# Will this change to a Trainium2 kernel pass its check?

The kernel runs 3 model parts in a row (internlm, longf, tinymoe) on the 8 cores of one Trainium2 chip. It is written with Tile and Bass and kept as a source tree under src/, which a build step joins into one file. The check builds it, runs it in the instruction-level simulator with the race detector on, and compares the outputs with a reference. The source before the change passes.

## The change

~~~diff
--- a/src/internlm/deliver.py
+++ b/src/internlm/deliver.py
@@ -31,6 +31,7 @@
     g, t, s = k.nc.gpsimd, k.t, k.s
     g.wait_ge(s.nv, 2)
     g.wait_ge(s.y0c, 1)
+    g.wait_ge(s.x5r, EIGHT * 3)
     for arm in g.switch_core_id(n=IDS):
         i, first = tile_of(rank(arm)), FIRST * (tile_of(rank(arm)) - 1)
         for lo, at, n in columns_of(rank(arm)):
--- a/src/schedule.py
+++ b/src/schedule.py
@@ -107,7 +107,6 @@
         attend.weigh_dve(k, u + 1)
         attend.mixed_dve(k, u)
     project.products_dve(k, 4)
-    project.sums(k, 4, k.nc.vector)
     attend.max_dve(k, 6)
     attend.max_dve(k, 7)
     attend.mixed_dve(k, 5)
@@ -131,6 +130,7 @@
     project.sums(k, 2, k.nc.gpsimd)
     gather.pool(k, 1)
     project.sums(k, 3, k.nc.gpsimd)
+    project.sums(k, 4, k.nc.gpsimd)
     gather.pool(k, 2)
     gather.pool(k, 3)
     gather.pool(k, 4)
@@ -219,6 +219,7 @@
 def mlp_sp(k):
     lplan.load_down(k)
     mplan.load_pieces(k, 2, 5)
+    enter.sent_sp(k)
 def mlp_pe(k):
     gates.pe(k)
     output.begin_pe(k, 1)
--- a/src/tinymoe/enter.py
+++ b/src/tinymoe/enter.py
@@ -1,5 +1,5 @@
 from src.common.exchange import send
-from src.common.routes import IDS, order, rank, to_any
+from src.common.routes import CORES, EIGHT, IDS, order, rank, to_any
 from src.common.stream import RING
 from src.common.types import ACT, ALU
 from src.tinymoe.config import CHUNKS, HALF, LOAD_GAIN, ROWS, SOURCES
@@ -36,6 +36,12 @@
     dve.wait_ge(k.s.hp, 1)
     rows = k.bank[7][:, 0 : ROWS * CHUNKS].rearrange("p (c t) -> p c t", c=CHUNKS)
     dve.tensor_tensor(t.hown, rows, t.gm.unsqueeze(2).to_broadcast([128, CHUNKS, ROWS]), ALU.mult).then_inc(k.s.hw, 1)
+def sent_sp(k):
+    for arm in k.nc.sync.switch_core_id(n=IDS):
+        if rank(arm) < SOURCES:
+            k.nc.sync.wait_ge(k.s.x5s, EIGHT * CORES)
+        else:
+            k.nc.sync.wait_ge(k.s.yb, 1)
 def pool(k):
     g, t, s = k.nc.gpsimd, k.t, k.s
     g.wait_ge(s.hw, 1)
--- a/src/tinymoe/plan.py
+++ b/src/tinymoe/plan.py
@@ -1,9 +1,8 @@
 from src.common import stream
 from src.common.arena import R1, R2, R4, SLOTS
-from src.common.routes import EIGHT
 from src.common.types import BF, F32
 from src.internlm.config import TILES
-from src.tinymoe.config import BIG_PIECES, CHUNKS, LOAD_GATES, PIECES, SOURCES, WIDTH
+from src.tinymoe.config import BIG_PIECES, CHUNKS, LOAD_GATES, PIECES, WIDTH
 PLACES = {
     "h": (R1 + 41600, (128, 3, 12, 32), BF), "y2": (R2 + 28288, (96, 1536), BF), "part": (R2 + 3712, (96, 1536), F32),
     "sg": (R2 + 19072, (128, 2, 4, 96), F32), "hid3": (R2 + 12928, (128, 2, 4, 96), BF), "s1": (R2 + 35200, (96, 4, 192), F32),
@@ -26,9 +25,8 @@
         return [(s.oo, 3), (s.up, 1)]
     if j == 4:
         return [(s.zz, 1)]
-    entered = [(s.x5r, EIGHT * SOURCES)]
     if j < 9:
-        return [(s.lo, 1), (s.up, 3), (s.dn, 2), *entered]
+        return [(s.oo, 3), (s.lo, 1), (s.up, 3), (s.dn, 2)]
     return [(s.mg, 1), (s.mu, 1), (s.mg, 2), (s.mu, 2), (s.dw, 1), (s.mg, 3)][j - 9 : j - 8]
 def load_small(k):
     stream.small(k.nc, k.ring, LOAD_GATES, [(k.t.gt, k.ins["tinymoe_gates"][:]), (k.t.gm, k.ins["tinymoe_g_m"].rearrange("(p c) -> p c", c=CHUNKS))])
@@ -38,7 +36,10 @@
         dst, src = getattr(k.t, f"piece{j}"), k.ins["tinymoe_w_" + kind][e]
         if kind == "down":
             src = src.rearrange("(f p) n -> p f n", p=128)
-            parts = [(dst[:, :, lo : lo + 512], src[:, :, lo : lo + 512]) for lo in range(0, WIDTH, 512)]
+            if j < EARLY:
+                parts = [(dst[:, :, lo : lo + 512], src[:, :, lo : lo + 512]) for lo in range(0, WIDTH, 512)]
+            else:
+                parts = [(dst[:, f], src[:, f]) for f in (slice(0, 2), slice(2, 3), slice(3, 4))]
         else:
             src = src.rearrange("(p c) n -> p c n", c=CHUNKS)
             of = lambda ap, c: ap.rearrange("p (a b) n -> p b a n", b=3)[:, c] if j < EARLY else ap[:, 4 * c : 4 * c + 4]
~~~

## Review

The diff moves project.sums for tile 4 from the vector engine to gpsimd, adds enter.sent_sp in mlp_sp, and drops the x5r wait from the piece loads. This look follows from the first two hunks in src/schedule.py: what stands before and after each changed line on its engine?

~~~text
$ cat -n src/schedule.py | sed -n '85,164p'
85	    attend.exp_act(k, 9)
86	    attend.turned_act(k, 8)
87	    attend.turned_act(k, 9)
88	def attention_dve(k):
89	    for i in range(2):
90	        for b in range(2):
91	            turn.dve(k, i, b)
92	    project.products_dve(k, 0)
93	    turn.dve(k, 2, 0)
94	    turn.dve(k, 2, 1)
95	    for i in range(2, 5):
96	        u = 2 * (i - 2)
97	        project.products_dve(k, i - 1)
98	        if u:
99	            attend.mixed_dve(k, u - 1)
100	        attend.max_dve(k, u)
101	        attend.max_dve(k, u + 1)
102	        if i < 4:
103	            turn.dve(k, i + 1, 0)
104	        attend.weigh_dve(k, u)
105	        if i < 4:
106	            turn.dve(k, i + 1, 1)
107	        attend.weigh_dve(k, u + 1)
108	        attend.mixed_dve(k, u)
109	    project.products_dve(k, 4)
110	    project.sums(k, 4, k.nc.vector)
111	    attend.max_dve(k, 6)
112	    attend.max_dve(k, 7)
113	    attend.mixed_dve(k, 5)
114	    attend.weigh_dve(k, 6)
115	    attend.weigh_dve(k, 7)
116	    attend.mixed_dve(k, 6)
117	    attend.max_dve(k, 8)
118	    attend.max_dve(k, 9)
119	    attend.mixed_dve(k, 7)
120	    attend.weigh_dve(k, 8)
121	    attend.weigh_dve(k, 9)
122	    attend.mixed_dve(k, 8)
123	    attend.mixed_dve(k, 9)
124	    deliver.clear_dve(k)
125	    output.dve(k, 0)
126	def attention_pool(k):
127	    consts.pool(k)
128	    project.sums(k, 0, k.nc.gpsimd)
129	    project.sums(k, 1, k.nc.gpsimd)
130	    gather.pool(k, 0)
131	    project.sums(k, 2, k.nc.gpsimd)
132	    gather.pool(k, 1)
133	    project.sums(k, 3, k.nc.gpsimd)
134	    gather.pool(k, 2)
135	    gather.pool(k, 3)
136	    gather.pool(k, 4)
137	    deliver.credit_pool(k)
138	    handover.pool(k)
139	    gather.sent_pool(k)
140	def longf_pe(k):
141	    warm.pe(k, 20, 6)
142	    for n in range(2):
143	        lproject.pe(k, n)
144	    for u in range(10, 14):
145	        lattend.scores_pe(k, u)
146	    for u in UNITS:
147	        lattend.turn_pe(k, u)
148	        if u > 10:
149	            lattend.mix_pe(k, u - 1)
150	        if u + 4 in UNITS:
151	            lattend.scores_pe(k, u + 4)
152	    lattend.mix_pe(k, 15)
153	def longf_act(k):
154	    for n in range(2):
155	        lproject.act(k, n)
156	    lattend.exp_act(k, 10)
157	    lattend.exp_act(k, 11)
158	    for u in UNITS:
159	        if u + 2 in UNITS:
160	            lattend.exp_act(k, u + 2)
161	        lattend.turned_act(k, u)
162	def longf_dve(k):
163	    lproject.bias_dve(k)
164	    for n in range(2):
~~~

Those lines showed that gpsimd runs gather.pool(k, 1), project.sums(k, 3), gather.pool(k, 2) in that order, with sums(k, 4) on vector at line 110. They did not show mlp_sp. This look follows from the third hunk of src/schedule.py: what stands ahead of sent_sp on the queue?

~~~text
$ cat -n src/schedule.py | sed -n '165,244p'
165	        lproject.dve(k, n)
166	    lattend.max_dve(k, 10)
167	    lattend.max_dve(k, 11)
168	    for u in UNITS:
169	        lattend.weigh_dve(k, u)
170	        if u + 2 in UNITS:
171	            lattend.max_dve(k, u + 2)
172	        if u > 10:
173	            lattend.mixed_dve(k, u - 1)
174	    lattend.mixed_dve(k, 15)
175	def longf_pool(k):
176	    handover.sent_pool(k)
177	    handover.halo_pool(k)
178	    deliver.pool(k)
179	    scatter.pool(k)
180	def longf_sp(k):
181	    lplan.load_up(k)
182	    mplan.load_pieces(k, 1, 2)
183	def longf_pe(k):
184	    warm.pe(k, 14, 6)
185	    for n in range(2):
186	        lproject.pe(k, n)
187	    for u in (10, 11, 12):
188	        lattend.scores_pe(k, u)
189	    lattend.turn_pe(k, 10)
190	    lattend.turn_pe(k, 11)
191	    lattend.mix_pe(k, 10)
192	    lattend.scores_pe(k, 13)
193	    lattend.turn_pe(k, 12)
194	    lattend.mix_pe(k, 11)
195	    lattend.scores_pe(k, 14)
196	    lattend.scores_pe(k, 15)
197	    lattend.mix_pe(k, 12)
198	    lattend.turn_pe(k, 13)
199	    for u in (14, 15):
200	        lattend.turn_pe(k, u)
201	        lattend.mix_pe(k, u - 1)
202	    lattend.mix_pe(k, 15)
203	def longf_act(k):
204	    for n in range(2):
205	        lproject.act(k, n)
206	    for step, u in zip("xxtxttxxtxtt", (10, 11, 10, 12, 11, 12, 13, 14, 13, 15, 14, 15)):
207	        (lattend.exp_act if step == "x" else lattend.turned_act)(k, u)
208	def longf_dve(k):
209	    lproject.bias_dve(k)
210	    for n in range(2):
211	        lproject.dve(k, n)
212	    steps = {"m": lattend.max_dve, "w": lattend.weigh_dve, "o": lattend.mixed_dve}
213	    for step, u in zip("mmwmwowommwomwowoo", (10, 11, 10, 12, 11, 10, 12, 11, 13, 14, 13, 12, 15, 14, 13, 15, 14, 15)):
214	        steps[step](k, u)
215	def longf_pool(k):
216	    handover.sent_pool(k)
217	    handover.halo_pool(k)
218	    scatter.pool(k)
219	def mlp_sp(k):
220	    lplan.load_down(k)
221	    mplan.load_pieces(k, 2, 5)
222	def mlp_pe(k):
223	    gates.pe(k)
224	    output.begin_pe(k, 1)
225	    for b in (3, 4, 5):
226	        output.block_pe(k, 1, b)
227	    loutput.pe(k)
228	    output.begin_pe(k, 2)
229	    output.block_pe(k, 2, 6)
230	    loutput.pair_pe(k)
231	    output.block_pe(k, 2, 7)
232	    warm.pe(k, 3, 6)
233	    mlp.turn_pe(k)
234	    warm.pe(k, 14, 6)
235	    for q in range(3):
236	        mlp.up_pe(k, q)
237	    for tile in range(2):
238	        for q in range(3):
239	            mlp.down_pe(k, tile, q)
240	    deliver.pe(k)
241	    warm.pe(k, 16, 5)
242	    finish.pe(k)
243	    warm.pe(k, 8, 5)
244	    enter.pair_pe(k)
~~~

The enter.py hunk adds waits on x5s and yb, and the plan.py hunk drops the wait on x5r for pieces 5 to 8, adds one on oo and keeps lo, up and dn. This look follows from those names in the diff: which lines of src/ increment, wait on or clear x5r, x5s, yb, nv, y0c, oo and hw?

~~~text
$ grep -rnE '\b(x5r|x5s|yb|nv|y0c|oo|hp|hw)\b' src
src/tinymoe/down.py:12:            pe.wait_ge(s.nv, 2)
src/tinymoe/experts.py:11:        pe.wait_ge(s.x5r, EIGHT * SOURCES)
src/tinymoe/experts.py:13:        pe.wait_ge(s.nv, 2)
src/tinymoe/reduce.py:42:            g.wait_ge(s.x5s, EIGHT * CORES)
src/tinymoe/layer.py:24:    recv, sent = tc.alloc_semaphore("x5r", fresh=True), tc.alloc_semaphore("x5s")
src/tinymoe/plan.py:15:LOCAL = "gp gq rq xs hp hw mg mu sl sb hd dw yy pd pa su zy2".split()
src/tinymoe/plan.py:16:REMOTE = ["x5r", "x6r", "x7r"]
src/tinymoe/plan.py:17:SENT = ["x5s", "x6s", "x7s"]
src/tinymoe/plan.py:26:        return [(s.oo, 3), (s.up, 1)]
src/tinymoe/plan.py:29:    entered = [(s.x5r, EIGHT * SOURCES)]
src/tinymoe/enter.py:7:    k.nc.scalar.wait_ge(k.s.yb, 1)
src/tinymoe/enter.py:11:    k.nc.tensor.wait_ge(k.s.yb, 1)
src/tinymoe/enter.py:32:    last.then_inc(k.s.hp, 1)
src/tinymoe/enter.py:36:    dve.wait_ge(k.s.hp, 1)
src/tinymoe/enter.py:38:    dve.tensor_tensor(t.hown, rows, t.gm.unsqueeze(2).to_broadcast([128, CHUNKS, ROWS]), ALU.mult).then_inc(k.s.hw, 1)
src/tinymoe/enter.py:41:    g.wait_ge(s.hw, 1)
src/tinymoe/enter.py:44:            send(g, to_any(arm, peer), t.h[:, rank(arm)], t.hown, s.x5r, s.x5s)
src/internlm/output.py:31:        last.then_inc(k.s.oo, 1)
src/internlm/output.py:34:    dve.wait_ge(k.s.oo, n + 1)
src/internlm/plan.py:17:LOCAL = "idl con sq tx xe acc rp ra ve kt ke sc mx ex rc nm pt te pv me oo ys nt nv zy".split()
src/internlm/plan.py:18:REMOTE = ["x1r0", "x1r1", "y0c", "y0r"]
src/internlm/deliver.py:13:            signal(g, arm, peer, s.y0c, s.y0cs)
src/internlm/deliver.py:29:        a.copy(dst[:, 384:1024], src[:, 384:1024]).then_inc(s.nv, 1)
src/internlm/deliver.py:32:    g.wait_ge(s.nv, 2)
src/internlm/deliver.py:33:    g.wait_ge(s.y0c, 1)
src/longf/plan.py:18:LOCAL = "bb lk lq ld la lo st pr rs ct xb xf xt xv up ge dn dc dd zz yb zy1".split()
src/longf/finish.py:21:    layernorm.scale_dve(k, 1, 2, t.y1b, t.vec[:, 3]).then_inc(s.yb, 1)
src/longf/finish.py:26:    g.wait_ge(k.s.yb, 1)
~~~

Lines 215 to 218 show that the later longf_pool leaves deliver.pool out, and mlp_sp ends with load_pieces(k, 2, 5), so sent_sp follows those pieces. Writers of y0r stayed unshown. This look follows from deliver.pool and sent_sp: where are deliver.pool and enter.pool called, and what follows mlp_sp on its queue?

~~~text
$ cat -n src/schedule.py | sed -n '245,324p'
245	    warm.pe(k, 3, 5)
246	    enter.pick_pe(k)
247	    warm.pe(k, 14, 5)
248	def mlp_act(k):
249	    loutput.act(k)
250	    k.nc.scalar.preload_act_table_set("gelu_apprx_tanh_and_others")
251	    for q in range(3):
252	        mlp.gelu_act(k, q)
253	    k.nc.scalar.preload_act_table_set("natural_log_exp_and_others")
254	    parts.copy_act(k)
255	    deliver.act(k)
256	    finish.act(k)
257	    enter.squares_act(k)
258	    enter.rms_act(k)
259	def mlp_dve(k):
260	    gates.diagonal_dve(k)
261	    gates.dve(k)
262	    output.dve(k, 1)
263	    loutput.dve(k)
264	    mlp.turned_dve(k)
265	    output.dve(k, 2)
266	    loutput.rest_dve(k)
267	    parts.copy_dve(k)
268	    parts.add_dve(k)
269	    finish.dve(k)
270	    enter.scale_dve(k)
271	    enter.gain_dve(k)
272	def mlp_pool(k):
273	    mlp.share_pool(k)
274	    parts.pool(k, 0)
275	    parts.pool(k, 1)
276	    enter.pool(k)
277	def experts_sp(k):
278	    mplan.load_pieces(k, 5, 15)
279	def experts_pe(k):
280	    for e in range(5):
281	        experts.pe(k, "gate", e)
282	        experts.pe(k, "up", e)
283	        if e:
284	            down.pe(k, e - 1)
285	    down.pe(k, 4)
286	def experts_act(k):
287	    k.nc.scalar.preload_act_table_set("silu_and_others")
288	    for e in range(5):
289	        experts.silu_act(k, e)
290	    reduce.copy_act(k, 1)
291	def experts_dve(k):
292	    for e in range(5):
293	        experts.hidden_dve(k, e)
294	    reduce.copy_dve(k, 0)
295	    reduce.copy_dve(k, 2)
296	    reduce.add_dve(k)
297	def experts_pool(k):
298	    deliver.pool(k)
299	    finish.clear_pool(k)
300	    finish.pool(k)
301	    reduce.clear_pool(k)
302	    finish.arrived_pool(k)
303	    reduce.scatter_pool(k)
304	    reduce.finish_pool(k)
305	ATTENTION = (consts.act, attention_sp, attention_pool, attention_pe, attention_act, attention_dve)
306	LONGF = (longf_sp, longf_pool, longf_pe, longf_act, longf_dve)
307	ARRIVAL = (deliver.arrived_sp,)
308	MLP = (mlp_sp, mlp_pool, mlp_pe, mlp_act, mlp_dve)
309	EXPERTS = (experts_sp, experts_pool, experts_pe, experts_act, experts_dve)
~~~

The grep listed x5r with its send at enter.py line 44 and a wait at experts.py line 11. This look follows from the deliver.py hunk, which adds an x5r wait to deliver.pool: what does deliver.pool read and send, and what does credit_pool and clear_dve do?

~~~text
$ cat -n src/internlm/deliver.py | sed -n '1,60p'
1	from src.common.exchange import send, signal
2	from src.common.routes import CORES, EIGHT, IDS, order, rank, to_any
3	from src.internlm.config import BLOCKS, FIRST, GROUP, UNITS, columns_of, tile_of
4	def clear_dve(k):
5	    dve, s = k.nc.vector, k.s
6	    dve.wait_ge(s.pv, UNITS)
7	    dve.memset(k.t.y0, 0.0).then_inc(s.zy, 1)
8	def credit_pool(k):
9	    g, s = k.nc.gpsimd, k.s
10	    g.wait_ge(s.zy, 1)
11	    for arm in g.switch_core_id(n=IDS):
12	        for peer in order(0) if rank(arm) == 0 else ():
13	            signal(g, arm, peer, s.y0c, s.y0cs)
14	def pe(k):
15	    pe, t, s = k.nc.tensor, k.t, k.s
16	    pe.wait_ge(s.ys, 4)
17	    pe.wait_ge(s.ge, 2)
18	    for src, bank, n in ((t.yT, 2, 128), (t.yT0, 3, FIRST)):
19	        for b in range(BLOCKS):
20	            last = pe.transpose(k.bank16[bank][0:n, 128 * b : 128 * b + 128], src[:, b], t.ident)
21	        last.then_inc(s.nt, 1)
22	def act(k):
23	    a, t, s = k.nc.scalar, k.t, k.s
24	    a.wait_ge(s.x1s, 8 * GROUP * (8 + 2 * 4))
25	    for n, (dst, bank, rows) in enumerate(((t.yn, 2, 128), (t.yn0, 3, FIRST))):
26	        a.wait_ge(s.nt, n + 1)
27	        src = k.bank16[bank][0:rows]
28	        a.copy(dst[:, 0:384].rearrange("t (q b) -> t b q", b=3), src[:, 0:384].rearrange("t (b q) -> t b q", b=3))
29	        a.copy(dst[:, 384:1024], src[:, 384:1024]).then_inc(s.nv, 1)
30	def pool(k):
31	    g, t, s = k.nc.gpsimd, k.t, k.s
32	    g.wait_ge(s.nv, 2)
33	    g.wait_ge(s.y0c, 1)
34	    for arm in g.switch_core_id(n=IDS):
35	        i, first = tile_of(rank(arm)), FIRST * (tile_of(rank(arm)) - 1)
36	        for lo, at, n in columns_of(rank(arm)):
37	            send(g, to_any(arm, 0), t.y0[:, i, lo : lo + n], t.yn[:, at : at + n], s.y0r, s.y0s)
38	            send(g, to_any(arm, 0), t.y0[first : first + FIRST, 0, lo : lo + n], t.yn0[:, at : at + n], s.y0r, s.y0s)
39	def arrived_sp(k):
40	    sp, s = k.nc.sync, k.s
41	    sp.wait_ge(s.y0s, EIGHT * 4)
42	    for arm in sp.switch_core_id(n=IDS):
43	        if rank(arm) == 0:
44	            sp.wait_ge(s.y0cs, CORES)
45	            sp.wait_ge(s.y0r, EIGHT * CORES * 4)
46	    sp.clobber_nop([sp.lower_ap(k.t.y0)])
47	    sp.nop().then_inc(s.y0d, 1)
~~~

The grep showed x5s counted by the send at enter.py line 44 and yb raised once at longf/finish.py line 21. This look follows from the enter.py hunk: which cores send?

~~~text
$ cat -n src/tinymoe/enter.py | sed -n '1,50p'
1	from src.common.exchange import send
2	from src.common.routes import IDS, order, rank, to_any
3	from src.common.stream import RING
4	from src.common.types import ACT, ALU
5	from src.tinymoe.config import CHUNKS, HALF, LOAD_GAIN, ROWS, SOURCES
6	def squares_act(k):
7	    k.nc.scalar.wait_ge(k.s.yb, 1)
8	    k.nc.scalar.activation(k.t.xn, k.t.y1b, ACT.Square, accum_out=k.t.ln[:, 4:5]).then_inc(k.s.rq, 1)
9	def pair_pe(k):
10	    k.nc.tensor.wait_ge(k.s.rq, 1)
11	    k.nc.tensor.wait_ge(k.s.yb, 1)
12	    k.nc.tensor.matmul(k.bank[4][:, 388:389], k.t.pair, k.t.ln[:, 4:5], start=True, stop=True).then_inc(k.s.rq, 1)
13	def rms_act(k):
14	    a, t, rq = k.nc.scalar, k.t, k.s.rq
15	    a.wait_ge(rq, 2)
16	    a.activation(t.ln[:, 5:6], k.bank[4][:, 388:389], ACT.Ln, scale=1.0 / HALF, bias=t.eps6).then_inc(rq, 1)
17	    a.wait_ge(rq, 3)
18	    a.activation(t.ln[:, 6:7], t.ln[:, 5:6], ACT.Exp, scale=-0.5).then_inc(rq, 1)
19	def scale_dve(k):
20	    k.nc.vector.wait_ge(k.s.rq, 4)
21	    k.nc.vector.tensor_scalar(k.t.xn, k.t.y1b, k.t.ln[:, 6:7], None, ALU.mult).then_inc(k.s.xs, 1)
22	def pick_pe(k):
23	    pe, t = k.nc.tensor, k.t
24	    pe.wait_ge(k.s.dd, 1)
25	    pe.wait_ge(k.s.xs, 1)
26	    columns = t.xn.rearrange("r (q c) -> r c q", c=CHUNKS)
27	    for c in range(CHUNKS):
28	        for copy in range(2):
29	            for h in range(2):
30	                out = k.bank[7][64 * copy + 32 * h : 64 * copy + 32 * h + 32, ROWS * c : ROWS * c + ROWS]
31	                last = pe.matmul(out, columns[:, c], t.pick[:, ROWS * h : ROWS * h + ROWS], start=True, stop=True, skip_group_check=True)
32	    last.then_inc(k.s.hp, 1)
33	def gain_dve(k):
34	    dve, t = k.nc.vector, k.t
35	    dve.wait_ge(k.ring[LOAD_GAIN % RING], 16 * (LOAD_GAIN // RING + 1))
36	    dve.wait_ge(k.s.hp, 1)
37	    rows = k.bank[7][:, 0 : ROWS * CHUNKS].rearrange("p (c t) -> p c t", c=CHUNKS)
38	    dve.tensor_tensor(t.hown, rows, t.gm.unsqueeze(2).to_broadcast([128, CHUNKS, ROWS]), ALU.mult).then_inc(k.s.hw, 1)
39	def pool(k):
40	    g, t, s = k.nc.gpsimd, k.t, k.s
41	    g.wait_ge(s.hw, 1)
42	    for arm in g.switch_core_id(n=IDS):
43	        for peer in order(rank(arm)) if rank(arm) < SOURCES else ():
44	            send(g, to_any(arm, peer), t.h[:, rank(arm)], t.hown, s.x5r, s.x5s)
~~~

The grep showed two lines of the pieces' gates, plan.py lines 26 and 29. This look follows from the plan.py hunk, which drops x5r and adds oo and keeps lo, up and dn for pieces 5 to 8: where does each piece lie in SLOTS?

~~~text
$ cat -n src/tinymoe/plan.py | sed -n '1,70p'
1	from src.common import stream
2	from src.common.arena import R1, R2, R4, SLOTS
3	from src.common.routes import EIGHT
4	from src.common.types import BF, F32
5	from src.internlm.config import TILES
6	from src.tinymoe.config import BIG_PIECES, CHUNKS, LOAD_GATES, PIECES, SOURCES, WIDTH
7	PLACES = {
8	    "h": (R1 + 41600, (128, 3, 12, 32), BF), "y2": (R2 + 28288, (96, 1536), BF), "part": (R2 + 3712, (96, 1536), F32),
9	    "sg": (R2 + 19072, (128, 2, 4, 96), F32), "hid3": (R2 + 12928, (128, 2, 4, 96), BF), "s1": (R2 + 35200, (96, 4, 192), F32),
10	    "got": (R4, (96, 8, 192), F32), "gm": (R4 + 6400, (128, 12), BF), "gt": (R4 + 6432, (96, 5), BF),
11	    "gtf": (R4 + 6464, (96, 5), F32), "gb": (R4 + 6496, (128, 5, 96), F32), "xn": (R4 + 8416, (128, 384), BF), "hown": (R4 + 9184, (128, 12, 32), BF),
12	    "tb": (R4 + 9952, (96, 192), BF), "diag": (R2 + 3712, (96, 5, 96), BF),
13	    **{f"piece{j}": (SLOTS[j % len(SLOTS)], (128, 4, 1536) if kind == "down" else (128, 12, 512), BF) for j, (kind, _) in enumerate(PIECES)},
14	}
15	LOCAL = "gp gq rq xs hp hw mg mu sl sb hd dw yy pd pa su zy2".split()
16	REMOTE = ["x5r", "x6r", "x7r"]
17	SENT = ["x5s", "x6s", "x7s"]
18	EARLY = 5
19	def room(k, j):
20	    s = k.s
21	    if j == 0:
22	        return [(s.tx, 2 * TILES), (s.sq, 3 * TILES), (s.acc, TILES)]
23	    if j == 1:
24	        return [(s.lk, 2), (s.lq, 2)]
25	    if j < 4:
26	        return [(s.oo, 3), (s.up, 1)]
27	    if j == 4:
28	        return [(s.zz, 1)]
29	    entered = [(s.x5r, EIGHT * SOURCES)]
30	    if j < 9:
31	        return [(s.lo, 1), (s.up, 3), (s.dn, 2), *entered]
32	    return [(s.mg, 1), (s.mu, 1), (s.mg, 2), (s.mu, 2), (s.dw, 1), (s.mg, 3)][j - 9 : j - 8]
33	def load_small(k):
34	    stream.small(k.nc, k.ring, LOAD_GATES, [(k.t.gt, k.ins["tinymoe_gates"][:]), (k.t.gm, k.ins["tinymoe_g_m"].rearrange("(p c) -> p c", c=CHUNKS))])
35	def load_pieces(k, lo, hi):
36	    for j in range(lo, hi):
37	        kind, e = PIECES[j]
38	        dst, src = getattr(k.t, f"piece{j}"), k.ins["tinymoe_w_" + kind][e]
39	        if kind == "down":
40	            src = src.rearrange("(f p) n -> p f n", p=128)
41	            parts = [(dst[:, :, lo : lo + 512], src[:, :, lo : lo + 512]) for lo in range(0, WIDTH, 512)]
42	        else:
43	            src = src.rearrange("(p c) n -> p c n", c=CHUNKS)
44	            of = lambda ap, c: ap.rearrange("p (a b) n -> p b a n", b=3)[:, c] if j < EARLY else ap[:, 4 * c : 4 * c + 4]
45	            parts = [(of(dst, c), of(src, c)) for c in range(3)]
46	        stream.large(k.nc, k.big, BIG_PIECES[j], [(parts, room(k, j))])
~~~

plan.py line 13 puts pieces into SLOTS by j modulo its length, and lines 29 to 31 gated pieces 5 to 8 on x5r; the bytes stayed unshown. Open hazards are slot overlap, the down split at line 41, the sums move, and queue order. This look follows from SLOTS and R1 to R4: what lies in those bytes?

~~~text
$ grep -rnE '\bR[0-9]\b.*[(+=]|SLOTS|BIG_PIECES =|PIECES =|SOURCES =|EIGHT =|CORES =' src
src/tinymoe/config.py:11:PIECES = [("gate", 0), ("up", 0), ("gate", 1), ("up", 1), ("down", 0), ("gate", 2), ("up", 2), ("down", 1),
src/tinymoe/config.py:13:BIG_PIECES = (5, 7, *range(9, 22))
src/tinymoe/plan.py:2:from src.common.arena import R1, R2, R4, SLOTS
src/tinymoe/plan.py:8:    "h": (R1 + 41600, (128, 3, 12, 32), BF), "y2": (R2 + 28288, (96, 1536), BF), "part": (R2 + 3712, (96, 1536), F32),
src/tinymoe/plan.py:9:    "sg": (R2 + 19072, (128, 2, 4, 96), F32), "hid3": (R2 + 12928, (128, 2, 4, 96), BF), "s1": (R2 + 35200, (96, 4, 192), F32),
src/tinymoe/plan.py:10:    "got": (R4, (96, 8, 192), F32), "gm": (R4 + 6400, (128, 12), BF), "gt": (R4 + 6432, (96, 5), BF),
src/tinymoe/plan.py:11:    "gtf": (R4 + 6464, (96, 5), F32), "gb": (R4 + 6496, (128, 5, 96), F32), "xn": (R4 + 8416, (128, 384), BF), "hown": (R4 + 9184, (128, 12, 32), BF),
src/tinymoe/plan.py:12:    "tb": (R4 + 9952, (96, 192), BF), "diag": (R2 + 3712, (96, 5, 96), BF),
src/tinymoe/plan.py:13:    **{f"piece{j}": (SLOTS[j % len(SLOTS)], (128, 4, 1536) if kind == "down" else (128, 12, 512), BF) for j, (kind, _) in enumerate(PIECES)},
src/main.py:7:EIGHT = ("core_a", "core_b", "hbm")
src/internlm/plan.py:7:    "gain": (R1, (128, 16), BF), "cs": (R1 + 32, (128, 2, 5, 64), BF), "ssq": (R1 + 1312, (128, 8), F32), "rms": (R1 + 1344, (128, 8), F32),
src/internlm/plan.py:8:    "lnv": (R1 + 1376, (128, 8), F32), "stat": (R1 + 1408, (128, 16, 4), F32), "rot": (R1 + 1664, (128, 2, 4, 3, 64), F32),
src/internlm/plan.py:9:    "qk": (R1 + 7808, (128, 2, 3, 128), BF), "qkT": (R1 + 9344, (128, 3, 640), BF), "v": (R1 + 13184, (128, 5, 128), BF), "hT": (R1 + 14464, (128, 2, 16, 128), BF),
src/internlm/plan.py:10:    "p": (R1 + 22656, (128, 2, 640), BF), "pn": (R1 + 25216, (128, 2, 640), BF), "pT": (R1 + 27776, (128, 2, 640), BF),
src/internlm/plan.py:11:    "mine": (R1 + 30336, (128, 5, 256), BF), "xo": (R1 + 32896, (128, 1024), BF), "xo0": (R1 + 34944, (32, 1024), BF),
src/internlm/plan.py:12:    "yT": (R1 + 36992, (128, 8, 128), BF), "yT0": (R1 + 39040, (128, 8, 32), BF), "yn": (R1 + 39552, (128, 1024), BF), "yn0": (R1 + 30336, (32, 1024), BF),
src/internlm/plan.py:13:    "junk": (R4, (128, 2048), BF), "y0": (R1 + 1664, (128, 5, 2048), BF),
src/common/arena.py:3:R1 = CONST + 2880
src/common/arena.py:4:R2 = R1 + 43904
src/common/arena.py:5:R4 = R2 + 41504
src/common/arena.py:6:A = R4 + 10336
src/common/arena.py:11:SLOTS = [zone + n * PIECE for zone in (A, B, C) for n in range(3)]
src/common/routes.py:3:CORES = 8
src/longf/plan.py:7:    "q": (R2, (128, 2, 256), BF), "kk": (R2 + 1024, (128, 2, 384), BF), "vv": (R2 + 2560, (128, 3, 192), BF),
src/longf/plan.py:8:    "lx": (R2 + 3712, (128, 2, 2, 3, 128), BF), "lown": (R2 + 8320, (128, 2, 3, 64), BF), "lmix": (R2 + 9088, (64, 3, 256), BF),
src/longf/plan.py:9:    "mixo": (R2 + 10624, (128, 6, 64), BF), "tmp": (R2 + 11392, (128, 384), F32), "x1": (R2 + 12928, (128, 384), F32),
src/longf/plan.py:10:    "x1b": (R2 + 14464, (128, 384), BF), "x1T": (R2 + 15232, (128, 3, 2, 64), BF), "xg": (R2 + 16000, (128, 4, 3, 2, 64), BF), "hid": (R2 + 19072, (128, 6, 256), BF),
src/longf/plan.py:11:    "part2": (R2 + 22144, (128, 2, 768), BF), "got2": (R2 + 28288, (128, 4, 384), BF), "sum2": (R2 + 31360, (128, 2, 384), F32),
src/longf/plan.py:12:    "y1b": (R2 + 34432, (128, 384), BF), "rows": (R2 + 35200, (128, 1536), BF), "vec": (R2 + 38272, (128, 4, 384), BF),
src/longf/plan.py:13:    "bqk": (R2 + 41344, (128, 4), BF), "bqf": (R2 + 41376, (128, 4), F32), "bn": (R2 + 41408, (128, 6), F32), "mv": (R2 + 41440, (128, 2), F32),
src/longf/plan.py:14:    "ln": (R2 + 41472, (128, 8), F32),
src/longf/plan.py:16:    "wu": (C + 16128, (128, 6, 768), BF), "wd": (C + 25344, (128, 6, 768), BF), "y1": (R2 + 22144, (128, 8, 384), BF),
~~~

The plan.py lines keep three parts per down piece, and the change cuts late ones by f instead of by 512 columns. This look follows from that hunk and from down.py line 12 in the grep: which part counts does the down reader await before each f and column block?

~~~text
$ cat -n src/tinymoe/down.py | sed -n '1,50p'
1	from src.common.stream import BIG, PARTS
2	from src.tinymoe.config import BIG_PIECES, BLOCKS, EXPERTS, HALF, PIECES, TOKENS
3	RESIDUAL = ([(0, 0, 0, 384), (384, 1, 0, 128)], [(0, 1, 128, 256), (256, 0, 0, 256)], [(0, 0, 256, 128), (128, 1, 0, HALF)])
4	def pe(k, e):
5	    pe, t, s, j = k.nc.tensor, k.t, k.s, PIECES.index(("down", e))
6	    pe.wait_ge(k.big[BIG_PIECES[j] % BIG], 16 * PARTS * (BIG_PIECES[j] // BIG + 1))
7	    pe.wait_ge(s.hd, e + 1)
8	    for b in range(3):
9	        y = k.bank[b][0:TOKENS]
10	        if e == 0 and b == 0:
11	            pe.wait_ge(s.dc, 1)
12	            pe.wait_ge(s.nv, 2)
13	        for f in range(BLOCKS):
14	            last = pe.matmul(y, t.hid3[:, e % 2, f], getattr(t, f"piece{j}")[:, f, 512 * b : 512 * b + 512], start=e == 0 and f == 0, stop=False, skip_group_check=True)
15	        if e == EXPERTS - 1:
16	            for at, h, lo, n in RESIDUAL[b]:
17	                last = pe.matmul(y[:, at : at + n], t.place[:, TOKENS * h : TOKENS * h + TOKENS], t.y1b[:, lo : lo + n], start=False, stop=True, skip_group_check=True)
18	            last.then_inc(s.yy, 1)
19	    if e < EXPERTS - 1:
20	        last.then_inc(s.dw, 1)
~~~

schedule.py line 110 had sums(k, 4) on vector, and its waits stayed unshown. This look follows from the names acc and sums in the diff and plan.py line 22, and from ARRIVAL at schedule.py line 307: who raises and awaits acc, and where are the phases joined?

~~~text
$ grep -rnE 'def sums|def products_dve|s\.(acc|rp|y0s|y0d|y0r|me)\b|t\.(prod|acc)|ARRIVAL|EXPERTS|MLP\b|LONGF\b|ATTENTION\b' src
src/tinymoe/gates.py:4:from src.tinymoe.config import EXPERTS, LOAD_GATES, TOKENS
src/tinymoe/gates.py:11:    for e in range(EXPERTS):
src/tinymoe/gates.py:17:    pe.wait_ge(s.me, FIRST_UNIT + UNITS)
src/tinymoe/gates.py:18:    pe.matmul(k.bank[7][:, 0 : EXPERTS * TOKENS], t.ones[0:TOKENS, :], t.diag.rearrange("t e u -> t (e u)"), start=True, stop=True).then_inc(s.gq, 1)
src/tinymoe/gates.py:22:    dve.tensor_copy(t.gb.rearrange("p e t -> p (e t)"), k.bank[7][:, 0 : EXPERTS * TOKENS]).then_inc(s.gp, 1)
src/tinymoe/down.py:2:from src.tinymoe.config import BIG_PIECES, BLOCKS, EXPERTS, HALF, PIECES, TOKENS
src/tinymoe/down.py:15:        if e == EXPERTS - 1:
src/tinymoe/down.py:19:    if e < EXPERTS - 1:
src/tinymoe/config.py:4:EXPERTS = 5
src/tinymoe/plan.py:22:        return [(s.tx, 2 * TILES), (s.sq, 3 * TILES), (s.acc, TILES)]
src/main.py:37:    section(k, "attention", k.s.go1, {}, schedule.ATTENTION)
src/main.py:38:    section(k, "longf", k.s.go2, {}, schedule.LONGF)
src/main.py:39:    section(k, "mlp", k.s.go3, {}, schedule.MLP)
src/main.py:40:    section(k, "experts", k.s.go4, {"y1": k.s.y1d, "y2": k.s.y2d}, schedule.EXPERTS)
src/main.py:41:    section(k, "arrival", None, {"y0": k.s.y0d}, schedule.ARRIVAL)
src/schedule.py:92:    project.products_dve(k, 0)
src/schedule.py:97:        project.products_dve(k, i - 1)
src/schedule.py:109:    project.products_dve(k, 4)
src/schedule.py:305:ATTENTION = (consts.act, attention_sp, attention_pool, attention_pe, attention_act, attention_dve)
src/schedule.py:306:LONGF = (longf_sp, longf_pool, longf_pe, longf_act, longf_dve)
src/schedule.py:307:ARRIVAL = (deliver.arrived_sp,)
src/schedule.py:308:MLP = (mlp_sp, mlp_pool, mlp_pe, mlp_act, mlp_dve)
src/schedule.py:309:EXPERTS = (experts_sp, experts_pool, experts_pe, experts_act, experts_dve)
src/internlm/turn.py:21:        dve.wait_ge(k.s.acc, i - 1)
src/internlm/project.py:8:        pe.wait_ge(k.s.rp, i - 1)
src/internlm/project.py:19:        last.then_inc(k.s.acc, 1)
src/internlm/project.py:20:def products_dve(k, i):
src/internlm/project.py:28:    dve.wait_ge(k.s.acc, i + 1)
src/internlm/project.py:34:    last.then_inc(k.s.rp, 1)
src/internlm/project.py:35:def sums(k, i, engine):
src/internlm/project.py:39:    engine.wait_ge(k.s.rp, i + 1)
src/internlm/project.py:46:    a.wait_ge(k.s.rp, i + 1)
src/internlm/attend.py:32:    softmax.mix_pe(k, u, k.bank[7][:, 0:128], [k.t.v[:, j] for j in range(i + 1)], [(k.s.ve, i + 1), (k.s.me, u)])
src/internlm/deliver.py:37:            send(g, to_any(arm, 0), t.y0[:, i, lo : lo + n], t.yn[:, at : at + n], s.y0r, s.y0s)
src/internlm/deliver.py:38:            send(g, to_any(arm, 0), t.y0[first : first + FIRST, 0, lo : lo + n], t.yn0[:, at : at + n], s.y0r, s.y0s)
src/internlm/deliver.py:41:    sp.wait_ge(s.y0s, EIGHT * 4)
src/internlm/deliver.py:45:            sp.wait_ge(s.y0r, EIGHT * CORES * 4)
src/internlm/deliver.py:47:    sp.nop().then_inc(s.y0d, 1)
src/internlm/gather.py:6:    g.wait_ge(s.me, GROUP * (i + 1))
src/common/softmax.py:52:    copy(dst, mix).then_inc(k.s.me, 1)
(43 lines in all)
~~~

Down.py line 6 waits for all PARTS before any f, so the new cut needs only three parts; y0, yn and h in R1 end at 22144, 41600 and 43904. The starts of zones B and C and the size PIECE stayed unshown. This look follows from SLOTS, line 16 of longf/plan.py, and sums: who lies there, who raises lo, up, dn, ra?

~~~text
$ grep -rnE '\([ABC]( \+|,)|^[ABC] =|^PIECE|^PARTS|^BIG|EIGHT.*= *[0-9(]|\.(ra|lo|dn|up|zz|dc)\b|engine\.' src
src/tinymoe/down.py:11:            pe.wait_ge(s.dc, 1)
src/tinymoe/reduce.py:7:    k.nc.gpsimd.wait_ge(k.s.zz, 3)
src/tinymoe/config.py:11:PIECES = [("gate", 0), ("up", 0), ("gate", 1), ("up", 1), ("down", 0), ("gate", 2), ("up", 2), ("down", 1),
src/tinymoe/config.py:13:BIG_PIECES = (5, 7, *range(9, 22))
src/tinymoe/plan.py:26:        return [(s.oo, 3), (s.up, 1)]
src/tinymoe/plan.py:28:        return [(s.zz, 1)]
src/tinymoe/plan.py:31:        return [(s.lo, 1), (s.up, 3), (s.dn, 2), *entered]
src/main.py:7:EIGHT = ("core_a", "core_b", "hbm")
src/internlm/config.py:18:BIG_O = (0, 1, 2, 3)
src/internlm/project.py:26:        dve.wait_ge(k.s.ra, i - 1)
src/internlm/project.py:38:        engine.wait_ge(k.s.kt, i - 1)
src/internlm/project.py:39:    engine.wait_ge(k.s.rp, i + 1)
src/internlm/project.py:41:    engine.tensor_tensor(qk[:, :, 0:64], rot[:, 0], rot[:, 1], ALU.subtract)
src/internlm/project.py:42:    engine.tensor_tensor(qk[:, :, 64:128], rot[:, 2], rot[:, 3], ALU.add).then_inc(k.s.ra, 1)
src/internlm/plan.py:14:    "x": (A, (128, 5, 2048), BF), "wq": (A + 20480, (128, 16, 256), BF), "wk": (A + 28672, (128, 16, 128), BF), "wv": (A + 32768, (128, 16, 128), BF),
src/internlm/plan.py:15:    "wo": (B, (128, 16, 1024), BF), "mixT": (B + 32768, (128, 8, 2, 160), BF),
src/internlm/heads.py:13:    pe.wait_ge(k.s.ra, i + 1)
src/common/arena.py:6:A = R4 + 10336
src/common/arena.py:7:PIECE = 12288
src/common/arena.py:8:B = A + 3 * PIECE
src/common/arena.py:9:C = B + 37888
src/common/arena.py:11:SLOTS = [zone + n * PIECE for zone in (A, B, C) for n in range(3)]
src/common/routes.py:6:EIGHT, SIXTEEN = 8, 16
src/common/softmax.py:37:        engine.wait_ge(k.s.pv, u - 1)
src/common/softmax.py:38:    engine.wait_ge(k.s.pt, u + 1)
src/common/softmax.py:39:    copy = engine.tensor_copy if engine is k.nc.vector else engine.copy
src/common/softmax.py:50:    engine.wait_ge(k.s.pv, u + 1)
src/common/softmax.py:51:    copy = engine.tensor_copy if engine is k.nc.vector else engine.copy
src/longf/parts.py:7:    k.nc.vector.wait_ge(k.s.dn, 1)
src/longf/parts.py:8:    k.nc.vector.tensor_copy(k.t.part2[:, 0], output_of(k, 0)).then_inc(k.s.dc, 1)
src/longf/parts.py:10:    k.nc.scalar.wait_ge(k.s.dn, 2)
src/longf/parts.py:14:    g.wait_ge(s.dd if tile else s.dc, 1)
src/longf/parts.py:22:    dve, t, zz = k.nc.vector, k.t, k.s.zz
src/longf/config.py:15:BIG_O, BIG_UP, BIG_DOWN = 4, 6, 8
src/longf/output.py:23:    last.then_inc(s.lo, 1)
src/longf/output.py:30:    dve.wait_ge(s.lo, 1)
src/longf/mlp.py:40:    last.then_inc(s.up, 1)
src/longf/mlp.py:42:    k.nc.scalar.wait_ge(k.s.up, q + 1)
src/longf/mlp.py:63:        last.then_inc(s.dn, 1)
src/longf/plan.py:15:    "wq2": (C, (128, 6, 192), BF), "wk2": (C + 2304, (128, 6, 192), BF), "wv2": (C + 4608, (128, 6, 192), BF), "wo2": (C + 6912, (128, 6, 768), BF),
(43 lines in all)
~~~

The earlier lines put sums at project.py line 35 with a wait on rp at line 39, which products_dve raises at line 34; lines 41 and 42 showed sums reading rot and writing qk, but what products_dve reads and writes stayed unshown. This look follows from the sums hunk: what do products_dve and sums read and write, and which waits guard each reuse?

~~~text
$ cat -n src/internlm/project.py | sed -n '1,60p'
1	from src.common.stream import RING
2	from src.common.types import ACT, ALU
3	from src.internlm.config import CHUNKS, LOAD_SIN, LOAD_W
4	QKV = (("wq", 0, 256), ("wk", 256, 384), ("wv", 384, 512))
5	def pe(k, i, lo, hi):
6	    pe, t, acc = k.nc.tensor, k.t, k.bank[2 + i % 2]
7	    if lo == 0 and i >= 2:
8	        pe.wait_ge(k.s.rp, i - 1)
9	        pe.wait_ge(k.s.ve, i - 1)
10	    for c in range(lo, hi):
11	        if c % 8 == 0:
12	            pe.wait_ge(k.s.xe, 2 * i + c // 8 + 1)
13	        if c % 8 == 0 and i == 0:
14	            for j in range(LOAD_W[c // 8] - 2, LOAD_W[c // 8] + 1):
15	                pe.wait_ge(k.ring[j % RING], 16 * (j // RING + 1))
16	        for n, (w, a, b) in enumerate(QKV):
17	            last = pe.matmul(acc[:, a:b], t.hT[:, i % 2, c], getattr(t, w)[:, c], start=c == 0 and n == 0, stop=c == CHUNKS - 1, skip_group_check=True)
18	    if hi == CHUNKS:
19	        last.then_inc(k.s.acc, 1)
20	def products_dve(k, i):
21	    dve, t = k.nc.vector, k.t
22	    if i == 0:
23	        for j in (LOAD_SIN - 1, LOAD_SIN):
24	            dve.wait_ge(k.ring[j % RING], 16 * (j // RING + 1))
25	    if i >= 2:
26	        dve.wait_ge(k.s.ra, i - 1)
27	    dve.wait_ge(k.s.sq, 3 * i + 3)
28	    dve.wait_ge(k.s.acc, i + 1)
29	    heads = k.bank[2 + i % 2][:, 0:384].rearrange("t (h e) -> t h e", h=3)
30	    lo, hi = heads[:, :, 0:64], heads[:, :, 64:128]
31	    cos, sin = (t.cs[:, n, i].unsqueeze(1).to_broadcast([128, 3, 64]) for n in range(2))
32	    for n, (part, turn) in enumerate(((lo, cos), (hi, sin), (hi, cos), (lo, sin))):
33	        last = dve.scalar_tensor_tensor(t.rot[:, i % 2, n], part, t.rms[:, i : i + 1], turn, ALU.mult, ALU.mult)
34	    last.then_inc(k.s.rp, 1)
35	def sums(k, i, engine):
36	    t = k.t
37	    if i >= 2:
38	        engine.wait_ge(k.s.kt, i - 1)
39	    engine.wait_ge(k.s.rp, i + 1)
40	    rot, qk = t.rot[:, i % 2], t.qk[:, i % 2]
41	    engine.tensor_tensor(qk[:, :, 0:64], rot[:, 0], rot[:, 1], ALU.subtract)
42	    engine.tensor_tensor(qk[:, :, 64:128], rot[:, 2], rot[:, 3], ALU.add).then_inc(k.s.ra, 1)
43	def value_act(k, i):
44	    a, t = k.nc.scalar, k.t
45	    a.wait_ge(k.s.sq, 3 * i + 3)
46	    a.wait_ge(k.s.rp, i + 1)
47	    a.activation(t.v[:, i], k.bank[2 + i % 2][:, 384:512], ACT.Copy, scale=t.rms[:, i : i + 1]).then_inc(k.s.ve, 1)
~~~

Project.py lines 36 to 42 showed sums waiting on kt and rp for any engine and raising ra. The zones put wo, mixT, wo2, wu and wd under pieces 5 to 8. Stream.large, the lines around the raise of oo at output.py line 31, where kt is raised, SOURCES's value and the section code were not read. Does the changed kernel pass the check?

## Verdict

1. The change moves sums(4) to gpsimd, delays deliver.pool until x5r, replaces the x5r gate of pieces 5 to 8 with sent_sp and oo, and recuts late down pieces.
2. deliver.pool, the weightiest risk: ahead of enter.pool its x5r wait would deadlock. longf_pool at schedule.py 175 calls it, but the definition at 215 to 218 replaces that one and LONGF (306) takes it. The call that counts is line 298 in experts_pool, after enter.pool (276). The wait can be met. h starts at R1+41600, where yn ends, so the delayed source is not overwritten by h.
3. sums(4): project.py 36 to 42 waits kt 3 and rp 5, raises ra and treats either engine alike. On gpsimd it follows sums(3), so ra stays ordered; heads.py 13 awaits ra. Its wait on products_dve(4) comes after mixed_dve(3), and gather.pool(2) follows, so no cycle shows.
4. Pieces 5 to 8: piece 5 covers wo and mixT, awaited by oo 3; pieces 6 to 8 cover wo2, wu and wd, awaited by lo, up and dn. The grep showed oo raised at output.py 31; the lines around it were not read: likely closed.
5. sent_sp awaits x5s from enter.py 44 on sources and yb elsewhere; load_down and pieces 2 to 4 stand ahead. order's length was not read, but reduce.py 42 awaits the same x5s count.
6. Down cut: three parts cover f 0 to 3; down.py 6 awaits all parts first. stream.large was not read: likely closed.

Forecast: passes.

## The check

~~~text
tile_stack_internlm_longf_tinymoe.py: 38 modules, 1513 lines
Relative error of output 0 in the simulator: 3.439e-03
Relative error of output 1 in the simulator: 5.692e-03
Relative error of output 2 in the simulator: 6.728e-03
1 passed
~~~

## What the pass rests on

The changed kernel passed, with relative errors of 3.439e-03, 5.692e-03 and 6.728e-03. This follows from the x5r wait in deliver.pool and from src/schedule.py lines 276 and 298. Does the kernel still end when deliver.pool stands ahead of enter.pool on gpsimd?

The order of enter.pool in mlp_pool before deliver.pool in experts_pool guards the new x5r wait. enter.pool issues, on the source cores, the gpsimd sends that raise x5r on the peers. With deliver.pool placed just ahead of enter.pool, gpsimd on each source core waits for x5r to reach EIGHT * 3 before the send that must raise it. The sends then never start, and sent_sp on those cores and the gate matmul in experts.py wait as well. The kernel should fail by deadlock, likely in the run with x5r among the named semaphores.

~~~diff
--- a/src/schedule.py
+++ b/src/schedule.py
@@ -274,6 +274,7 @@
     mlp.share_pool(k)
     parts.pool(k, 0)
     parts.pool(k, 1)
+    deliver.pool(k)
     enter.pool(k)
 def experts_sp(k):
     mplan.load_pieces(k, 5, 15)
@@ -296,7 +297,6 @@
     reduce.copy_dve(k, 2)
     reduce.add_dve(k)
 def experts_pool(k):
-    deliver.pool(k)
     finish.clear_pool(k)
     finish.pool(k)
     reduce.clear_pool(k)
~~~

A deadlock is likely: gpsimd waits for x5r in deliver.pool ahead of the enter.pool sends that raise it. The simulator likely stops with a message that names a wait on x5r, and the outputs are not compared.

~~~text
tile_stack_internlm_longf_tinymoe.py: 38 modules, 1513 lines
E   concourse.bass_interp.DeadlockException: Deadlock detected!
Core 5 deadlocked waiting for Sem134 (x5r), sem=0 is_ge 24 in I-15763
Core 5 deadlocked waiting for Sem190 (mg), sem=0 is_ge 1 in I-20571
Core 5 deadlocked waiting for Sem192 (sl), sem=0 is_ge 1 in I-20587
Core 5 deadlocked waiting for Sem134 (x5r), sem=0 is_ge 24 in I-19995
Core 5 deadlocked waiting for Sem190 (mg), sem=0 is_ge 1 in I-17400:  SP DMACopy wait:S[mg]>=1 out=[dt.bfloat16@timed_kernel/piece9_190_set:[[6144, 128], [1, 2048]]] in=[dt.bfloat16@tinymoe_w_up_set+2359296:[[6144, 128], [1, 2048]]] queue=qSPDynamicHW mode=Copy oob_is_err=True cce_op=AluOpType.bypass single_packet=False ant_dge_precooked=True  update:S[big0]+=16 layer=timed_kernel
(cores stuck: [0, 1, 2, 3, 4, 5, 6, 7]; every core's waits and its program are in check.log)
1 failed
~~~

## Why

In the changed kernel, gpsimd runs enter.pool at the end of mlp_pool and deliver.pool first in experts_pool, both in src/schedule.py. On cores with rank below SOURCES, enter.pool in src/tinymoe/enter.py issues the sends that raise x5r, so the new wait in src/internlm/deliver.py stands behind them. This version passed. With deliver.pool moved just ahead of enter.pool, the run deadlocked: core 5 waited for x5r at 0 against 24, and all eight cores were stuck. The two runs bear out this order alone; they do not isolate the move of sums(4), the new gates of pieces 5 to 8, sent_sp or the down cut. In these runs, waits on x5r were met where the sends of enter.pool were not queued behind such a wait on gpsimd, and deadlocked where they were.

Read before the verdict: src/schedule.py:85-164, src/schedule.py:165-244, src/schedule.py:245-324, src/internlm/deliver.py:1-60, src/tinymoe/enter.py:1-50, src/tinymoe/plan.py:1-70, src/tinymoe/down.py:1-50, src/internlm/project.py:1-60.
